# Will this change to a Trainium2 kernel pass its check?

The kernel runs 3 model parts in a row (fnetl, yuan, dsdec) on the 8 cores of one Trainium2 chip. It is written with Tile and Bass and kept as a source tree under src/, which a build step joins into one file. The check builds it, runs it in the instruction-level simulator with the race detector on, and compares the outputs with a reference. The source before the change passes.

## The change

~~~diff
--- a/src/dsdec/stage_cache.py
+++ b/src/dsdec/stage_cache.py
@@ -42,7 +42,7 @@
         m3, cos = a["M3"][:64, 0:64], a["TURN3"][:64, 0:1]
         dve.tick(nc.vector.scalar_tensor_tensor(m3, a["CB"][:64, IDENT : IDENT + 64], cos, a["M3"][:64, 64:128], ALU.mult, ALU.add))
         jobs = [(a["WUKT"][:, h, :], [a["WUK"][:, k, 128 * h : 128 * h + 128] for k in range(KC)], 128) for h in range(2)]
-        turn_tiles(kit, s, range(7), jobs + sequence_jobs(kit, b) + sequence_jobs(kit, then, range(count)), until="WG3:2")
+        turn_tiles(kit, s, range(7), jobs + sequence_jobs(kit, b) + sequence_jobs(kit, then, range(count)), until="WU3:2")
         s.last()
         s.ends(pe, *a.get("WUK", "CB", f"LAT{b}", f"ROT{b}", f"LAT{then}"))
         s.ends(act, *a.get("WUKT", f"LATT{b}", f"ROTT{b}", f"LATT{then}"))
--- a/src/yuan/stage_ffn.py
+++ b/src/yuan/stage_ffn.py
@@ -9,7 +9,7 @@
     count, up_from = FT[m][1], 64 if FT[m][1] <= 64 else 0
     gate, up = (kit.arena.bank(bank, T) for bank in BANKS[m % 4])
     return gate[:count, :], up[up_from : up_from + count, :]
-def products(kit, m, *quarters):
+def products(kit, m, *quarters, began=None):
     a, (first, count), per = kit.arena, FT[m], KD // 4
     for quarter in quarters:
         half, at = quarter // 2, per * (quarter % 2)
@@ -20,14 +20,15 @@
                     out, a[f"{name}{half}"][:, k, first : first + count], got[:, :, k, :],
                     start=quarter == 0 and k == 0, stop=quarter == 3 and k == at + per - 1,
                 )
+                if began:
+                    began, _ = None, began(ins)
     return ins
 def first(kit):
     pe = kit.pe
     with kit.section("yuan_ffn_first") as s:
-        pe.hold(kit.nc.sync, pe.tick(products(kit, 0, 0)))
-        products(kit, 0, 1)
-        for m in range(1, 4):
-            ins = products(kit, m, 0, 1)
+        for m in range(4):
+            ins = products(kit, m, 0, 1, began=lambda first: pe.tick(first) if m == 0 else None)
+        pe.hold(kit.nc.sync, 1)
         pe.hold(kit.nc.gpsimd, pe.tick(ins))
         kit.pool.tick(kit.nc.gpsimd.nop())
         s.last()
@@ -63,7 +64,7 @@
         s.ends(act, a["GT"])
         s.ends(dve, *a.get("GT", "RATE"))
         s.ends(pe, *a.get("IN0", "IN1", "GATE0", "UP0", "GATE1", "UP1"))
-        kit.stream.feed(until="WU3:0", after=(pe, full))
+        kit.stream.feed(until="WG3:1", after=(pe, full))
         nc.scalar.preload_act_table_set(norm.TABLES)
         def product(blocks, outs):
             for m, out in zip(blocks, outs):
~~~

## Review

The diff changes products and first in src/yuan/stage_ffn.py, and moves two stream limits, to WG3:1 and WU3:2. This look opens src/yuan/stage_ffn.py from its first line: which tiles and banks do the products use, what did the old tick and hold order, and who waits on that count?

~~~text
$ cat -n src/yuan/stage_ffn.py | sed -n '1,80p'
1	from concourse import mybir
2	from src.common import evacuate, norm
3	from src.common.layout import cols
4	from src.yuan.config import FT, KD, LATE, ROWS, T
5	SILU, MULT = mybir.ActivationFunctionType.Silu, mybir.AluOpType.mult
6	BANKS = ((4, 5), (6, 7), (0, 1), (2, 3))
7	SHORT = FT[-1][1]
8	def outputs(kit, m):
9	    count, up_from = FT[m][1], 64 if FT[m][1] <= 64 else 0
10	    gate, up = (kit.arena.bank(bank, T) for bank in BANKS[m % 4])
11	    return gate[:count, :], up[up_from : up_from + count, :]
12	def products(kit, m, *quarters):
13	    a, (first, count), per = kit.arena, FT[m], KD // 4
14	    for quarter in quarters:
15	        half, at = quarter // 2, per * (quarter % 2)
16	        got = a[f"IN{half}"][:].rearrange("p r (k t) -> p r k t", k=KD // 2)
17	        for k in range(at, at + per):
18	            for out, name in zip(outputs(kit, m), ("GATE", "UP")):
19	                ins = kit.nc.tensor.matmul(
20	                    out, a[f"{name}{half}"][:, k, first : first + count], got[:, :, k, :],
21	                    start=quarter == 0 and k == 0, stop=quarter == 3 and k == at + per - 1,
22	                )
23	    return ins
24	def first(kit):
25	    pe = kit.pe
26	    with kit.section("yuan_ffn_first") as s:
27	        pe.hold(kit.nc.sync, pe.tick(products(kit, 0, 0)))
28	        products(kit, 0, 1)
29	        for m in range(1, 4):
30	            ins = products(kit, m, 0, 1)
31	        pe.hold(kit.nc.gpsimd, pe.tick(ins))
32	        kit.pool.tick(kit.nc.gpsimd.nop())
33	        s.last()
34	        s.ends(pe, *kit.arena.get("IN0", "GATE0", "UP0"))
35	        s.ends_all(pe)
36	def run(kit, aside):
37	    nc, a, pe, act, dve = kit.nc, kit.arena, kit.pe, kit.act, kit.dve
38	    with kit.section("yuan_ffn") as s:
39	        made = []
40	        kit.stream.feed(until="GCR")
41	        kit.stream.hold(nc.tensor, "GATE1:0", "UP1:0")
42	        for m in range(4):
43	            products(kit, m, 2)
44	        kit.stream.hold(nc.tensor, "GATE1:1", "UP1:1")
45	        for m, (_, count) in enumerate(FT):
46	            if m >= 4:
47	                dve.hold(nc.tensor, made[m - 4])
48	                products(kit, m, 0, 1, 2)
49	            full = pe.tick(products(kit, m, 3))
50	            (gate, up), scaled, gated = outputs(kit, m), a["GT"][:count, m % 2], a["SG"][:count, m % 2, :]
51	            pe.hold(nc.vector, full)
52	            rate = a["RATE"][:count].rearrange("p r t -> p (r t)")
53	            over = dve.tick(nc.vector.tensor_tensor(scaled[:, 0, :], gate, rate, MULT))
54	            dve.tick(nc.vector.tensor_tensor(scaled[:, 1, :], up, rate, MULT))
55	            dve.hold(nc.scalar, over)
56	            act.hold(nc.vector, act.tick(nc.scalar.activation(gated, scaled[:, 0, :], SILU)))
57	            dve.chain()
58	            if m == len(FT) - 1:
59	                nc.vector.tensor_tensor(a["HID"][64 : 64 + count, m, :], gated, scaled[:, 1, :], MULT)
60	            made.append(dve.tick(nc.vector.tensor_tensor(a["HID"][:count, m, :], gated, scaled[:, 1, :], MULT)))
61	            if m == 3:
62	                kit.stream.aside(nc.scalar, aside, 0)
63	        s.ends(act, a["GT"])
64	        s.ends(dve, *a.get("GT", "RATE"))
65	        s.ends(pe, *a.get("IN0", "IN1", "GATE0", "UP0", "GATE1", "UP1"))
66	        kit.stream.feed(until="WU3:0", after=(pe, full))
67	        nc.scalar.preload_act_table_set(norm.TABLES)
68	        def product(blocks, outs):
69	            for m, out in zip(blocks, outs):
70	                for k in range(len(FT) - 1):
71	                    if m == 0:
72	                        dve.hold(nc.tensor, made[k])
73	                    nc.tensor.matmul(out, a["WDN"][:, k, cols(m)], a["HID"][:, k, :], start=k == 0, stop=False)
74	            if blocks[0] == 0:
75	                dve.hold(nc.tensor, made[-1])
76	            return [
77	                nc.tensor.matmul(out, a["WDN"][half, len(FT) - 1, cols(m)], a["HID"][half, len(FT) - 1, :], start=False, stop=True)
78	                for half, m, out in zip((slice(0, SHORT), slice(64, 64 + SHORT)), blocks, outs)
79	            ]
80	        def last_rows(part):
~~~

Line 27 of src/yuan/stage_ffn.py held sync on a tick after quarter 0 of block 0; the hunk ticks a first matmul and holds the literal 1. This grep for the definitions of tick, hold, chain, feed, ends and section follows those calls: in which files are they set?

~~~text
$ grep -rnE 'def (tick|hold|chain|feed|ends|ends_all|last|section|aside|begin|reset|turn_tiles|sequence_jobs)\b' src
src/common/section.py:13:    def ends(self, line, *tensors):
src/common/section.py:15:    def ends_all(self, *lines):
src/common/section.py:23:    def last(self):
src/common/kit.py:19:    def section(self, name):
src/common/lines.py:6:    def tick(self, instruction):
src/common/lines.py:10:    def hold(self, engine, count=None):
src/common/lines.py:12:    def chain(self):
src/common/stream.py:22:    def feed(self, size=None, *, until=None, after=None, window=None):
src/common/stream.py:31:    def aside(self, engine, loads, lane):
src/common/stream.py:56:    def hold(self, engine, *keys):
src/dsdec/stage_cache.py:7:def turn_tiles(kit, s, banks, jobs, **fed):
src/dsdec/stage_cache.py:51:def sequence_jobs(kit, b, which=range(KC + 1)):
~~~

The grep placed feed, aside and the stream's hold in src/common/stream.py at lines 22 to 56, and tick and the line's hold in src/common/lines.py. This look opens src/common/stream.py: how far does feed issue for a given until, on which queue, and what wait does after add?

~~~text
$ cat -n src/common/stream.py | sed -n '1,75p'
1	from collections import namedtuple
2	RING = 7
3	Load = namedtuple("Load", "key target dst src")
4	Ticket = namedtuple("Ticket", "section sem value")
5	def kilobytes(load):
6	    return load.dst.free_nbytes() / 1024
7	class Stream:
8	    def __init__(self, tc):
9	        self.nc = tc.nc
10	        self.sems = [tc.alloc_semaphore(f"stream_{i}") for i in range(RING)]
11	        self.counts = [0] * RING
12	        self.turn = 0
13	        self.section = None
14	        self.group = []
15	        self.pending, self.tickets = [], {}
16	        self.sides = [tc.alloc_semaphore(f"stream_side{i}") for i in range(2)]
17	    def enter(self, section):
18	        self.section, self.counts = section, [0] * RING
19	    def plan(self, *lists):
20	        for loads in lists:
21	            self.pending += loads
22	    def feed(self, size=None, *, until=None, after=None, window=None):
23	        if after:
24	            after[0].hold(self.nc.sync, after[1])
25	        if until:
26	            size = sum(map(kilobytes, self.pending[: 1 + max(i for i, x in enumerate(self.pending) if x.key == until)]))
27	        while self.pending and size >= kilobytes(self.pending[0]) - 0.01:
28	            load = self.pending.pop(0)
29	            size -= kilobytes(load)
30	            self.start(load, window)
31	    def aside(self, engine, loads, lane):
32	        for load in loads:
33	            engine.dma_start(load.dst, load.src).then_inc(self.sides[lane], 16)
34	        for load in loads:
35	            self.section.at(self.sides[lane], 16 * len(loads), (load.target,))
36	            self.tickets[load.key] = [Ticket(self.section, self.sides[lane], 16 * len(loads))]
37	    def start(self, load, window=None):
38	        engine = self.nc.sync
39	        if self.group and self.group[-1].key != load.key:
40	            self.close()
41	        i = self.turn % RING
42	        for before in (RING, window):
43	            j = (self.turn - before) % RING if before else i
44	            if before and not self.group and self.counts[j]:
45	                engine.wait_ge(self.sems[j], self.counts[j])
46	        engine.dma_start(load.dst, load.src).then_inc(self.sems[i], 16)
47	        self.counts[i] += 16
48	        self.group.append(load)
49	    def close(self):
50	        if self.group:
51	            i = self.turn % RING
52	            self.section.at(self.sems[i], self.counts[i], {id(load.target): load.target for load in self.group}.values())
53	            self.tickets.setdefault(self.group[0].key, []).append(Ticket(self.section, self.sems[i], self.counts[i]))
54	            self.group = []
55	            self.turn += 1
56	    def hold(self, engine, *keys):
57	        self.close()
58	        for ticket in (t for key in keys for t in self.tickets[key]):
59	            if ticket.section is self.section:
60	                engine.wait_ge(ticket.sem, ticket.value)
~~~

Lines 22-47 of src/common/stream.py showed that feed pops pending loads through the last entry with the until key, all on sync, and that after puts one wait on sync before them. The grep placed tick and hold in src/common/lines.py: what does tick return, and does the literal 1 equal the first tick of a section?

~~~text
$ cat -n src/common/lines.py | sed -n '1,40p'
1	class Line:
2	    def __init__(self, tc, engine, name):
3	        self.engine = engine
4	        self.sem = tc.alloc_semaphore(f"line_{name}")
5	        self.n = 0
6	    def tick(self, instruction):
7	        instruction.then_inc(self.sem, 1)
8	        self.n += 1
9	        return self.n
10	    def hold(self, engine, count=None):
11	        engine.wait_ge(self.sem, self.n if count is None else count)
12	    def chain(self):
13	        self.engine.wait_ge(self.sem, self.n)
~~~

The stream walk depends on the order of the pending loads. This grep follows those keys and the names WG3 and WU3 from the diff: where are they queued, placed, fed and held?

~~~text
$ grep -rnE 'WG3|WU3|\bWG\b|\bWU\b|"WG|"WU[^K]|stream\.(plan|feed|enter)|yuan_ffn_first|stage_ffn' src
src/schedule.py:6:from src.dsdec import stage_ffn as dsdec_ffn
src/schedule.py:10:from src.fnetl import stage_ffn, stage_norm, stage_rows
src/schedule.py:14:from src.yuan import stage_ffn as yuan_ffn
src/schedule.py:22:    kit.stream.plan(
src/schedule.py:47:        stage_ffn.odd(kit)
src/schedule.py:51:        stage_ffn.even_up(kit)
src/schedule.py:55:        stage_ffn.even_down(kit)
src/common/section.py:10:        self.kit.stream.enter(self)
src/common/plan.py:57:    "WU1": ("D", 0, (128, 8, 512), bf),
src/common/plan.py:113:    "WG3": ("A", 0, (128, 16, 684), bf),
src/common/plan.py:114:    "WU3": ("A", 21888, (128, 16, 684), bf),
src/common/plan.py:132:    "WUV": ("H", 2048, (128, 4, 256), bf),
src/fnetl/stage_rows.py:11:        kit.stream.feed(until="WU1:0")
src/fnetl/stage_rows.py:27:        kit.stream.feed(until="TABF", after=(pool, pool.tick(nc.gpsimd.nop())))
src/fnetl/stage_ffn.py:28:            ins = nc.tensor.matmul(sums[:, m : m + 1], a["WU1"][:, k, cols(m)], column[:, k : k + 1], start=k == 0, stop=k == KD - 1)
src/fnetl/stage_ffn.py:37:            ins = nc.tensor.matmul(a.bank(banks[m], ALL), a["WU1"][:, k, cols(m)], got[:, :, k, :], start=k == 0, stop=k == KD - 1)
src/fnetl/stage_ffn.py:73:        kit.stream.feed(until="CSN", after=(pe, 2))
src/fnetl/stage_ffn.py:83:        s.ends(pe, *a.get("IN0", "H1", "WU1", "WD1", "VECB"))
src/fnetl/stage_ffn.py:91:        kit.stream.feed(until="WV", after=(pe, 2))
src/fnetl/stage_ffn.py:95:        s.ends(pe, *a.get("IN1", "WU1"))
src/fnetl/stage_ffn.py:106:        kit.stream.feed(until="LAT2", after=(pe, 1))
src/fnetl/loads.py:16:    out += layout.load(kit, "WU1", "fnetl_w_m0up", 2) + [constants.load_of(kit, "TABF", constants.tables())]
src/fnetl/stage_norm.py:4:from src.fnetl import stage_ffn
src/fnetl/stage_norm.py:18:        count, rate = norm.centered(kit, full, banks, sums, vec(kit, "fnetl_g_b0"), tokens=HALF, meanwhile=lambda: stage_ffn.even_down_ahead(kit, 0, 4))
src/fnetl/stage_norm.py:21:        folds = FoldHalves(kit, ("WQ", range(stage_ffn.FIRST_FOLDS)))
src/fnetl/stage_norm.py:23:            stage_ffn.even_down_ahead(kit, 4, stage_ffn.AHEAD)
src/fnetl/stage_norm.py:24:            folds.steps(stage_ffn.FIRST_FOLDS)
src/dsdec/stage_out.py:7:        kit.stream.feed(until="WD30:1", after=(kit.pool, kit.pool.tick(nc.gpsimd.nop())))
src/dsdec/stage_out.py:18:                w = a["WUV"][:, k, 128 * head : 128 * head + 128]
src/dsdec/stage_out.py:33:        s.ends(pe, *a.get("CB", "GC", "GCT", "WUV", "WO3", "MX3"))
src/dsdec/stage_cache.py:22:            kit.stream.feed(**fed, after=(pe, pe.n))
src/dsdec/stage_cache.py:45:        turn_tiles(kit, s, range(7), jobs + sequence_jobs(kit, b) + sequence_jobs(kit, then, range(count)), until="WG3:2")
src/dsdec/stage_ffn.py:26:            outs = (gates[m // 3][:count, m % 3, :], "WG3"), (ups[m // 3][at : at + count, m % 3, :], "WU3")
src/dsdec/stage_ffn.py:78:        s.ends(pe, *a.get("X3T", "GO0", "GO1", "CB", "SQ3", "ONES_B", "WG3", "WU3", "HID3", "WD30", "WD31"))
src/dsdec/stage_attend.py:97:        kit.stream.feed(until="WU3:3", after=(kit.pool, kit.pool.tick(nc.gpsimd.nop())))
src/dsdec/loads.py:22:    return out + [latent(kit, "WUV", "dsdec_w_uv"), Load("GCR", a["GCR"], a["GCR"][:, :], ins["dsdec_g_c"][:].unsqueeze(0).to_broadcast([3, 512]))]
src/dsdec/loads.py:25:    out = layout.paired(layout.load(kit, "WG3", "dsdec_w_gate", 4), layout.load(kit, "WU3", "dsdec_w_up", 4))
src/yuan/stage_ffn.py:26:    with kit.section("yuan_ffn_first") as s:
src/yuan/stage_ffn.py:40:        kit.stream.feed(until="GCR")
src/yuan/stage_ffn.py:66:        kit.stream.feed(until="WU3:0", after=(pe, full))
(41 lines in all)
~~~

src/common/lines.py tick returns the running line count, so whether 1 is that count depends on a reset not shown there. The second grep placed WG3 and WU3 in region A at src/common/plan.py:113-114. This look reads that table: which tiles share the bytes of region A, and where do the IN, GATE and UP tiles lie?

~~~text
$ cat -n src/common/plan.py | sed -n '50,129p'
50	    "PS": ("A", 34432, (128, 2, 8, 80), bf),
51	    "PX": ("W8", 0, (128, 8, 80), bf),
52	    "TABF": ("C", 8768, (128, 316), f32),
53	    "VECR": ("C", 10816, (128, 128), bf),
54	    "CSN": ("C", 11584, (80, 2, 4, 64), bf),
55	    "Y0R": ("W11", 2048, (128, 1024), bf),
56	    "H1": ("C", 12800, (128, 4, 640), bf),
57	    "WU1": ("D", 0, (128, 8, 512), bf),
58	    "WD1": ("D", 8192, (128, 4, 1024), bf),
59	    "FOLD": ("H", 0, (128, 4, 256), bf),
60	    "VS": ("W1", 0, (128, 8, 80), f32),
61	    "CV": ("W2", 0, (128, 8, 80), f32),
62	    "SQ": ("W2", 2560, (128, 8, 80), bf),
63	    "X1B0": ("W2", 3840, (128, 8, 40), bf),
64	    "X1B1": ("W2", 4480, (128, 8, 40), bf),
65	    "VB": ("W7", 0, (128, 8, 80), bf),
66	    "Y0T": ("W8", 0, (128, 8, 80), bf),
67	    "SUME": ("C", 17920, (128, 8, 320), bf),
68	    "CVE": ("C", 7680, (128, 8, 40), f32),
69	    "SQE": ("C", 8960, (128, 8, 40), bf),
70	    "VBE": ("C", 9600, (128, 8, 40), bf),
71	    "VSE": ("C", 10240, (128, 8, 40), f32),
72	    "SUM0": ("H", 2048, (128, 8, 320), bf),
73	    "SUM1": ("H", 7168, (128, 8, 320), bf),
74	    "OUT0": ("OUT", 0, (128, 8, 320), bf),
75	    "OUT1": ("OUT", 5120, (128, 8, 320), bf),
76	    "IN0": ("IN", 0, (128, 8, 320), bf),
77	    "IN1": ("IN", 5120, (128, 8, 320), bf),
78	    "GATE0": ("A", 0, (128, 8, 688), bf),
79	    "UP0": ("A", 11008, (128, 8, 688), bf),
80	    "GATE1": ("A", 22016, (128, 8, 688), bf),
81	    "UP1": ("A", 33024, (128, 8, 688), bf),
82	    "WQ": ("B", 0, (128, 16, 256), bf),
83	    "WK": ("B", 8192, (128, 16, 256), bf),
84	    "WV": ("B", 16384, (128, 16, 256), bf),
85	    "WO": ("B", 24576, (128, 2, 2048), bf),
86	    "WDN": ("C", 0, (128, 6, 2048), bf),
87	    "ZR": ("W12", 0, (128, 8, 40), bf),
88	    "LNZ": ("K", 5472, (128, 80), f32),
89	    "RATEZ": ("W9", 0, (128, 8, 40), f32),
90	    "CRS": ("W1", 0, (128, 2, 320), f32),
91	    "GZ": ("C", 2560, (128, 8, 320), bf),
92	    "GZC": ("C", 7680, (128, 8, 320), bf),
93	    "PTT": ("D", 0, (128, 2, 3, 320), bf),
94	    "V": ("D", 3840, (128, 3, 256), bf),
95	    "P": ("D", 5376, (128, 2, 3, 320), bf),
96	    "QK": ("D", 9216, (128, 4, 320), bf),
97	    "AB0": ("D", 11776, (128, 2, 2, 320), bf),
98	    "AB1": ("W6", 0, (128, 2, 2, 320), bf),
99	    "MIX": ("D", 14336, (128, 2, 320), bf),
100	    "X2": ("W1", 0, (128, 16, 40), f32),
101	    "GT": ("W2", 0, (128, 2, 2, 320), bf),
102	    "RATE": ("W7", 0, (128, 8, 40), f32),
103	    "SQ2": ("W2", 2560, (128, 16, 40), bf),
104	    "H2T0": ("W2", 3840, (128, 8, 40), bf),
105	    "H2T1": ("W2", 4480, (128, 8, 40), bf),
106	    "HID": ("W6", 0, (128, 6, 320), bf),
107	    "SG": ("W9", 0, (128, 2, 320), bf),
108	    "Y1T": ("W8", 0, (128, 8, 40, 2), bf),
109	    "Y1R": ("W11", 0, (80, 1024), bf),
110	    "XM": ("W11", 0, (128, 16, 24), bf),
111	    "P240": ("W7", 0, (128, 8, 24), bf),
112	    "P241": ("W7", 384, (128, 8, 24), bf),
113	    "WG3": ("A", 0, (128, 16, 684), bf),
114	    "WU3": ("A", 21888, (128, 16, 684), bf),
115	    "WD30": ("C", 0, (128, 6, 1024), bf),
116	    "WD31": ("C", 12288, (128, 6, 1024), bf),
117	    "LATT0": ("B", 0, (128, 4, 1024), bf),
118	    "LATT1": ("B", 8192, (128, 4, 1024), bf),
119	    "LATT2": ("B", 16384, (128, 4, 1024), bf),
120	    "ROTT0": ("B", 24576, (128, 1024), bf),
121	    "ROTT1": ("B", 26624, (128, 1024), bf),
122	    "ROTT2": ("B", 28672, (128, 1024), bf),
123	    "WQ3": ("D", 0, (128, 16, 384), bf),
124	    "WKV": ("W14", 0, (128, 16, 72), bf),
125	    "LAT0": ("F", 0, (128, 8, 512), bf),
126	    "LAT1": ("F", 8192, (128, 8, 512), bf),
127	    "LAT2": ("F", 16384, (128, 8, 512), bf),
128	    "ROT0": ("F", 24576, (128, 8, 64), bf),
129	    "ROT1": ("F", 25600, (128, 8, 64), bf),
~~~

The grep placed the loads of WG3 and WU3 at src/dsdec/loads.py:25, built by paired and load with 4 parts each. This look reads that file: in which order do the loads of WG3, WU3 and their neighbours stand, and what comes between WU3:0 and WG3:1?

~~~text
$ cat -n src/dsdec/loads.py | sed -n '1,45p'
1	from src.common import layout
2	from src.common.stream import Load
3	from src.dsdec.config import D, FT, KC, TILES
4	def sequence(kit, b):
5	    a, ins = kit.arena, kit.ins
6	    whole = ins["dsdec_lat_past"][b].rearrange("(p t) c -> p t c", t=TILES)
7	    out = [Load(f"ROT{b}", a[f"ROT{b}"], a[f"ROT{b}"][:], ins["dsdec_rot_past"][b].rearrange("(p t) c -> p t c", t=TILES))]
8	    return out + [Load(f"LAT{b}", a[f"LAT{b}"], a[f"LAT{b}"][:, t : t + 4], whole[:, t : t + 4]) for t in (0, 4)]
9	def angles(kit):
10	    t, out = kit.arena["TURN3"], []
11	    for c, name in enumerate(("dsdec_cos", "dsdec_sin")):
12	        out += [Load("TURN3", t, t[32 * h : 32 * h + 32, c : c + 1], kit.ins[name][:, :].rearrange("o e -> e o")) for h in range(2)]
13	    return out
14	def latent(kit, place, name):
15	    return Load(place, kit.arena[place], kit.arena[place][:], kit.ins[name][:, :, :].rearrange("(k p) h e -> p k (h e)", k=KC))
16	def keys(kit):
17	    return layout.load(kit, "WKV", "dsdec_w_kv")
18	def first(kit):
19	    a, ins, out = kit.arena, kit.ins, []
20	    out += sequence(kit, 0) + angles(kit) + [latent(kit, "WUK", "dsdec_w_uk")] + sequence(kit, 1)
21	    out += layout.load(kit, "WQ3", "dsdec_w_q")
22	    return out + [latent(kit, "WUV", "dsdec_w_uv"), Load("GCR", a["GCR"], a["GCR"][:, :], ins["dsdec_g_c"][:].unsqueeze(0).to_broadcast([3, 512]))]
23	def rest(kit):
24	    a, ins = kit.arena, kit.ins
25	    out = layout.paired(layout.load(kit, "WG3", "dsdec_w_gate", 4), layout.load(kit, "WU3", "dsdec_w_up", 4))
26	    src = ins["dsdec_w_o"]
27	    out[6:6] = [Load("WO3", a["WO3"], a["WO3"][:, h, :], src[128 * h : 128 * h + 128, :]) for h in range(2)]
28	    src, half = ins["dsdec_w_down"], D // 2
29	    return out + [
30	        Load(f"WD3{part}:{m}", a[f"WD3{part}"], a[f"WD3{part}"][:count, m, :], src[first : first + count, half * part : half * part + half])
31	        for part in range(2) for m, (first, count) in enumerate(FT)
32	    ]
~~~

src/dsdec/loads.py:25 pairs the four parts of WG3 and WU3 (paired likely alternates), and line 27 inserts WO3 at index 6. src/common/plan.py:78-81 and 113-114 put GATE0 to UP1 and WG3, WU3 in region A. The src/common/section.py that the grep named is next: what do ends, last and at wait for, and what resets line counts?

~~~text
$ cat -n src/common/section.py | sed -n '1,70p'
1	class Section:
2	    def __init__(self, kit, name):
3	        self.kit, self.done, self.freed = kit, {}, set()
4	        self.guard = kit.tc.tile_critical(name=name, done=self.done)
5	    def __enter__(self):
6	        for line in self.kit.lines:
7	            line.n = 0
8	        self.kit.arena.touched.clear()
9	        self.kit.arena.used.clear()
10	        self.kit.stream.enter(self)
11	        self.guard.__enter__()
12	        return self
13	    def ends(self, line, *tensors):
14	        self.at(line.sem, line.n, tensors)
15	    def ends_all(self, *lines):
16	        for line in lines:
17	            self.ends(line, *(self.kit.arena.banks[i] for i in sorted(self.kit.arena.touched - self.freed)))
18	    def frees(self, line, *banks):
19	        self.freed |= set(banks)
20	        self.ends(line, *(self.kit.arena.banks[i] for i in banks))
21	    def at(self, sem, value, tensors):
22	        self.done.setdefault((sem, value), []).extend(t[:] for t in tensors)
23	    def last(self):
24	        for line in self.kit.lines:
25	            if line.n:
26	                line.chain()
27	                line.tick(line.engine.nop())
28	                self.at(line.sem, line.n, ())
29	    def __exit__(self, *exc):
30	        self.kit.stream.close()
31	        listed = {t.name for tensors in self.done.values() for t in tensors}
32	        missing = {name for name in self.kit.arena.used if self.kit.arena.placed[name].name not in listed}
33	        assert exc[0] or not missing, f"done= leaves out {sorted(missing)}: the section would drain"
34	        for line in self.kit.lines:
35	            assert exc[0] or not line.n or (line.sem, line.n) in self.done, "last() is missing"
36	        return self.guard.__exit__(*exc)
~~~

The WG3:2 hunk lies in turn_tiles' caller in src/dsdec/stage_cache.py, and the grep showed the feed at its line 22 with after taken from pe.n. This look reads the file: where in the job loop is feed placed, on what count does it wait, and can sync block what the jobs need?

~~~text
$ cat -n src/dsdec/stage_cache.py | sed -n '1,62p'
1	from concourse import mybir
2	from src.common.constants import IDENT, TURN_D
3	from src.common.layout import cols
4	from src.dsdec.config import KC, TILES
5	ALU, BF = mybir.AluOpType, mybir.dt.bfloat16
6	FED_AFTER = 3
7	def turn_tiles(kit, s, banks, jobs, **fed):
8	    nc, a, pe = kit.nc, kit.arena, kit.pe
9	    left = []
10	    for n, (dst, tiles, rows) in enumerate(jobs):
11	        if n >= len(banks):
12	            line, count = left[n - len(banks)]
13	            line.hold(nc.tensor, count)
14	        width = 128 * len(tiles)
15	        out = a.bank(banks[n % len(banks)], width, rows=rows, dtype=BF)
16	        for j, tile in enumerate(tiles):
17	            ins = nc.tensor.transpose(out[:, 128 * j : 128 * j + 128], tile, a["CB"][:, :128])
18	        line, engine = (kit.dve, nc.vector) if n % 2 else (kit.act, nc.scalar)
19	        copy = nc.vector.tensor_copy if n % 2 else nc.scalar.copy
20	        pe.hold(engine, pe.tick(ins))
21	        if fed and n == FED_AFTER:
22	            kit.stream.feed(**fed, after=(pe, pe.n))
23	        left.append((line, line.tick(copy(dst, out))))
24	        if n >= len(jobs) - len(banks):
25	            s.frees(line, banks[n % len(banks)])
26	def turn(kit, b, banks, first=0):
27	    a, pe, act, dve = kit.arena, kit.pe, kit.act, kit.dve
28	    with kit.section(f"dsdec_turn{b}") as s:
29	        turn_tiles(kit, s, banks, sequence_jobs(kit, b, range(first, KC + 1)))
30	        s.last()
31	        s.ends(pe, *a.get(f"LAT{b}", f"ROT{b}", "CB"))
32	        s.ends(act, *a.get(f"LATT{b}", f"ROTT{b}"))
33	        s.ends(dve, *a.get(f"LATT{b}", f"ROTT{b}"))
34	        s.ends_all(pe, act, dve)
35	def run(kit, b, then, count):
36	    nc, a, pe, act, dve = kit.nc, kit.arena, kit.pe, kit.act, kit.dve
37	    with kit.section("dsdec_prepare") as s:
38	        nc.vector.memset(a["QP"][:], 0.0)
39	        turn = nc.vector.tensor_scalar_mul(a["M3"][:64, 64:128], a["CB"][:64, TURN_D : TURN_D + 64], a["TURN3"][:64, 1:2])
40	        dve.tick(turn)
41	        dve.chain()
42	        m3, cos = a["M3"][:64, 0:64], a["TURN3"][:64, 0:1]
43	        dve.tick(nc.vector.scalar_tensor_tensor(m3, a["CB"][:64, IDENT : IDENT + 64], cos, a["M3"][:64, 64:128], ALU.mult, ALU.add))
44	        jobs = [(a["WUKT"][:, h, :], [a["WUK"][:, k, 128 * h : 128 * h + 128] for k in range(KC)], 128) for h in range(2)]
45	        turn_tiles(kit, s, range(7), jobs + sequence_jobs(kit, b) + sequence_jobs(kit, then, range(count)), until="WG3:2")
46	        s.last()
47	        s.ends(pe, *a.get("WUK", "CB", f"LAT{b}", f"ROT{b}", f"LAT{then}"))
48	        s.ends(act, *a.get("WUKT", f"LATT{b}", f"ROTT{b}", f"LATT{then}"))
49	        s.ends(dve, *a.get("WUKT", "QP", "M3", "TURN3", f"LATT{b}", f"ROTT{b}", f"LATT{then}"))
50	        s.ends_all(pe, act, dve)
51	def sequence_jobs(kit, b, which=range(KC + 1)):
52	    a, jobs = kit.arena, []
53	    for k in which:
54	        if k < KC:
55	            jobs.append((a[f"LATT{b}"][:, k, :], [a[f"LAT{b}"][:, t, cols(k)] for t in range(TILES)], 128))
56	        else:
57	            jobs.append((a[f"ROTT{b}"][:64, :], [a[f"ROT{b}"][:, t, :] for t in range(TILES)], 64))
58	    return jobs
~~~

WU3:2 now starts earlier into region A, where src/common/plan.py:113-114 place WG3 and WU3. This grep asks which further tiles of the plan share region A, how paired and load order the parts, and which line counters a section resets in src/common and src/schedule.py.

~~~text
$ grep -rnE '\("A", |def paired|def load\b|zip\(|f"\{(name|place|key)\}:|\.n = 0|yuan_ffn|with_section|dsdec_cache|stage_cache|stage_attend|loads\.(rest|first)|dsdec_loads' src
src/schedule.py:4:from src.dsdec import loads as dsdec_loads
src/schedule.py:5:from src.dsdec import stage_attend, stage_cache, stage_out, stage_queries
src/schedule.py:14:from src.yuan import stage_ffn as yuan_ffn
src/schedule.py:23:        fnetl_loads.plan(kit), yuan_loads.plan(kit), yuan_loads.gate_up(kit, 0)[2:], dsdec_loads.sequence(kit, 2),
src/schedule.py:24:        yuan_loads.gate_up(kit, 1), yuan_loads.down(kit), dsdec_loads.first(kit), dsdec_loads.rest(kit),
src/schedule.py:70:        stage_cache.turn(kit, 2, (4, 7, 5, 6))
src/schedule.py:77:        yuan_ffn.first(kit)
src/schedule.py:80:    yuan_ffn.run(kit, dsdec_loads.keys(kit))
src/schedule.py:85:    stage_cache.run(kit, 0, 1, 3)
src/schedule.py:89:    stage_cache.turn(kit, 1, (6, 7), first=3)
src/schedule.py:90:    stage_attend.run(kit, lambda s: stage_finish.summed(kit, s, 0))
src/common/evacuate.py:13:        for m, out, count in zip(pair, outs, full):
src/common/section.py:7:            line.n = 0
src/common/lines.py:5:        self.n = 0
src/common/plan.py:42:    "X": ("A", 0, (128, 5, 512), bf),
src/common/plan.py:43:    "CD": ("A", 5120, (128, 4, 1024), bf),
src/common/plan.py:44:    "SD": ("A", 13312, (128, 4, 1024), bf),
src/common/plan.py:45:    "CT": ("A", 21504, (80, 2, 2, 640), bf),
src/common/plan.py:47:    "CTT": ("A", 26624, (128, 5, 320), bf),
src/common/plan.py:48:    "PT": ("A", 29824, (128, 4, 2, 160), bf),
src/common/plan.py:49:    "XH": ("A", 32384, (80, 2, 512), bf),
src/common/plan.py:50:    "PS": ("A", 34432, (128, 2, 8, 80), bf),
src/common/plan.py:78:    "GATE0": ("A", 0, (128, 8, 688), bf),
src/common/plan.py:79:    "UP0": ("A", 11008, (128, 8, 688), bf),
src/common/plan.py:80:    "GATE1": ("A", 22016, (128, 8, 688), bf),
src/common/plan.py:81:    "UP1": ("A", 33024, (128, 8, 688), bf),
src/common/plan.py:113:    "WG3": ("A", 0, (128, 16, 684), bf),
src/common/plan.py:114:    "WU3": ("A", 21888, (128, 16, 684), bf),
src/common/layout.py:4:def load(kit, place, name, pieces=1, first=0):
src/common/layout.py:8:    keys = [f"{place}:{i}" for i in range(pieces)] if pieces > 1 else [place]
src/common/layout.py:11:        for key, i in zip(keys, range(0, blocks, step))
src/common/layout.py:13:def paired(first, second):
src/common/layout.py:14:    return [one for pair in zip(first, second) for one in pair]
src/build.py:158:def load(name):
src/fnetl/stage_ffn.py:53:        for m, out in zip(blocks, outs):
src/fnetl/dft.py:35:        for count, (_, blocks) in zip(turned, CT_BANKS):
src/dsdec/stage_ffn.py:33:                for m_, x in zip(halves, x4):
src/dsdec/stage_ffn.py:40:                for m_, x in zip(halves, x4):
src/yuan/stage_ffn.py:18:            for out, name in zip(outputs(kit, m), ("GATE", "UP")):
src/yuan/stage_ffn.py:26:    with kit.section("yuan_ffn_first") as s:
(44 lines in all)
~~~

The three reads showed section.py:6-7 zeroing the counts, src/dsdec/stage_cache.py:21-22 feeding behind pe.n, and region A holding WG3 and WU3 after GATE0 to UP1 (plan.py:78-81). The earlier feed list was cut at 40 lines. This grep asks which calls feed, hold or wait on sync, including any later until key.

~~~text
$ grep -rnE 'stream\.(feed|hold|aside|enter)|\.sync\b' src
src/schedule.py:104:            store(kit, nc.sync, i)
src/schedule.py:109:    for half, engine in enumerate((nc.scalar, nc.sync)):
src/common/section.py:10:        self.kit.stream.enter(self)
src/common/stream.py:24:            after[0].hold(self.nc.sync, after[1])
src/common/stream.py:38:        engine = self.nc.sync
src/common/constants.py:42:    kit.stream.aside(engine, loads, 1)
src/common/constants.py:54:    kit.stream.hold(nc.vector, "MASKS")
src/common/constants.py:62:    kit.stream.hold(nc.tensor, "VECR")
src/fnetl/stage_rows.py:11:        kit.stream.feed(until="WU1:0")
src/fnetl/stage_rows.py:14:        kit.stream.aside(nc.scalar, [constants.own_masks(kit, rank * 128), Load("XH", a["XH"], a["XH"][:], rows)], 0)
src/fnetl/stage_rows.py:27:        kit.stream.feed(until="TABF", after=(pool, pool.tick(nc.gpsimd.nop())))
src/fnetl/stage_ffn.py:52:            kit.stream.hold(nc.tensor, f"WD1:{i}")
src/fnetl/stage_ffn.py:73:        kit.stream.feed(until="CSN", after=(pe, 2))
src/fnetl/stage_ffn.py:91:        kit.stream.feed(until="WV", after=(pe, 2))
src/fnetl/stage_ffn.py:106:        kit.stream.feed(until="LAT2", after=(pe, 1))
src/fnetl/dft.py:12:    kit.stream.hold(nc.tensor, "CT")
src/fnetl/dft.py:27:    nc, a, pe, act, dve, hold = kit.nc, kit.arena, kit.pe, kit.act, kit.dve, kit.stream.hold
src/dsdec/stage_out.py:7:        kit.stream.feed(until="WD30:1", after=(kit.pool, kit.pool.tick(nc.gpsimd.nop())))
src/dsdec/stage_cache.py:22:            kit.stream.feed(**fed, after=(pe, pe.n))
src/dsdec/stage_attend.py:97:        kit.stream.feed(until="WU3:3", after=(kit.pool, kit.pool.tick(nc.gpsimd.nop())))
src/yuan/stage_ffn.py:27:        pe.hold(kit.nc.sync, pe.tick(products(kit, 0, 0)))
src/yuan/stage_ffn.py:40:        kit.stream.feed(until="GCR")
src/yuan/stage_ffn.py:41:        kit.stream.hold(nc.tensor, "GATE1:0", "UP1:0")
src/yuan/stage_ffn.py:44:        kit.stream.hold(nc.tensor, "GATE1:1", "UP1:1")
src/yuan/stage_ffn.py:62:                kit.stream.aside(nc.scalar, aside, 0)
src/yuan/stage_ffn.py:66:        kit.stream.feed(until="WU3:0", after=(pe, full))
src/yuan/stage_ffn.py:87:        kit.stream.hold(nc.tensor, "WDN")
src/yuan/stage_finish.py:18:        kit.stream.feed(until="WD31:5", after=(pe, warm.pad(kit, 5, 24)), window=3)
src/yuan/prepare.py:14:                kit.stream.hold(nc.scalar, place)
~~~

The grep listed sync holds and feeds; after WU3:0 at src/yuan/stage_ffn.py:66 come stage_cache.py:22, stage_attend.py:97, stage_out.py:7 and stage_finish.py:18, none keyed to a popped load. One hazard stays open: WU3:2 fills A bytes earlier. Do the opening lines of src/common/plan.py, cited by the region search, show regions overlapping A?

~~~text
$ cat -n src/common/plan.py | sed -n '1,49p'
1	from concourse import mybir
2	bf, f32 = mybir.dt.bfloat16, mybir.dt.float32
3	REGIONS = {
4	    "K": 7552,
5	    "A": 44032,
6	    "B": 32768,
7	    "C": 24576,
8	    "D": 16384,
9	    "F": 27648,
10	    "H": 12288,
11	    "OUT": 10240,
12	    "IN": 10240,
13	    "W1": 2560,
14	    "W2": 6144,
15	    "W6": 4864,
16	    "W7": 1280,
17	    "W8": 1280,
18	    "W9": 1664,
19	    "W11": 4096,
20	    "W12": 768,
21	    "W13": 1920,
22	    "W14": 2304,
23	}
24	PLACES = {
25	    "CB": ("K", 0, (128, 444), bf),
26	    "ONES_B": ("K", 1280, (128, 128), bf),
27	    "ZEROS": ("K", 4960, (128, 256), bf),
28	    "IDF": ("K", 1536, (128, 128), f32),
29	    "VECB": ("K", 2048, (128, 108), bf),
30	    "YGA": ("K", 2272, (128, 16), f32),
31	    "EPS": ("K", 2336, (128, 1), f32),
32	    "TURN3": ("K", 2368, (128, 2), bf),
33	    "COS2": ("K", 2400, (128, 320), bf),
34	    "SIN2": ("K", 3040, (128, 320), bf),
35	    "M3": ("K", 3680, (128, 128), bf),
36	    "STAT": ("K", 4064, (128, 64), f32),
37	    "LNR": ("K", 4320, (128, 160), f32),
38	    "GCR": ("K", 4960, (3, 512), bf),
39	    "QP": ("K", 5984, (128, 5, 3, 32), bf),
40	    "IMW": ("K", 6944, (128, 2, 128), bf),
41	    "MASKS": ("K", 7488, (128, 3), f32),
42	    "X": ("A", 0, (128, 5, 512), bf),
43	    "CD": ("A", 5120, (128, 4, 1024), bf),
44	    "SD": ("A", 13312, (128, 4, 1024), bf),
45	    "CT": ("A", 21504, (80, 2, 2, 640), bf),
46	    "X1R": ("C", 0, (128, 2, 8, 40), f32),
47	    "CTT": ("A", 26624, (128, 5, 320), bf),
48	    "PT": ("A", 29824, (128, 4, 2, 160), bf),
49	    "XH": ("A", 32384, (80, 2, 512), bf),
~~~

The last read shows regions listed with separate sizes, A having 44032 bytes, and no region declared inside another there; actual allocation was not read. What Tile adds at section entry also stays unread. Does the changed kernel pass?

## Verdict

1. The change moves WG3:1 into yuan_ffn and WU3:1-2's end into dsdec_prepare, and lets sync leave yuan_ffn_first after one matmul. 2. Region A: WG3:1 is 4 x 684 x 2 = 5472 bytes at 5472, inside GATE0 (plan.py:78,113). The feed waits for full, the tick of the last block's products (stage_ffn.py:49,66). PE products precede that tick. Closed. 3. WU3:2 starts at 21888 + 2 x 5472 = 32832 and ends at 38304, over GATE1 and UP1. Sync waits for a dsdec_prepare PE tick (stage_cache.py:20-22), after yuan_ffn's products on PE; line 65 also lists both tiles. Closed for those readers. 4. Queue: pairing puts WU3:2 sixth, before WO3 inserted at index 6 (loads.py:25-27), so the keys stay pending and WO3 is not advanced. Ring waits are on earlier loads (stream.py:42-46); no cycle found. 5. Early hold: section.py:6-7 zeroes counts, so the first matmul's tick is 1 and the literal matches; the next tick is 2, as before. Matmul order and start/stop flags are unchanged. Sync leaves earlier, and loads through GCR have no after wait (line 40). yuan_ffn_first reads IN0, GATE0 and UP0; GATE1 starts at 22016, where UP0 ends. 6. Weighing most, still open: Tile's entry waits and clearing, unread. The wait has the same count and engine but now covers only the first matmul; the loads through GCR do not write IN0, GATE0 or UP0, so likely no new race. Outcome: passes.

Forecast: passes.

## The check

~~~text
tile_stack_fnetl_yuan_dsdec.py: 40 modules, 2145 lines
Relative error of output 0 in the simulator: 3.311e-03
Relative error of output 1 in the simulator: 6.543e-03
Relative error of output 2 in the simulator: 7.509e-03
1 passed
~~~

## What the pass rests on

The check passed, with relative errors 3.311e-03, 6.543e-03 and 7.509e-03, which does not show what protects WG3:1. Its bytes lie in GATE0 (src/common/plan.py:78,113), and the feed line's after puts a wait on full ahead of the loads. Without that wait, does the race detector report the loads of WG3:0, WU3:0 and WG3:1 against the PE reads?

The after=(pe, full) of the feed in yuan_ffn makes sync wait until the last block's products are done before it starts WG3:0, WU3:0 and WG3:1. WG3:0 and WG3:1 cover the first 10944 bytes of region A, where GATE0 lies, and blocks 4 and 5 still read GATE0 in this section. Without the wait, the ring waits of the stream order the loads behind earlier loads, not behind these matmuls. The kernel should fail with a data race between the WG3 loads and the reads of GATE0.

~~~diff
--- a/src/yuan/stage_ffn.py
+++ b/src/yuan/stage_ffn.py
@@ -64,7 +64,7 @@
         s.ends(act, a["GT"])
         s.ends(dve, *a.get("GT", "RATE"))
         s.ends(pe, *a.get("IN0", "IN1", "GATE0", "UP0", "GATE1", "UP1"))
-        kit.stream.feed(until="WG3:1", after=(pe, full))
+        kit.stream.feed(until="WG3:1")
         nc.scalar.preload_act_table_set(norm.TABLES)
         def product(blocks, outs):
             for m, out in zip(blocks, outs):
~~~

Data race: the detector likely raises RaceCondition for a sync DMA into WG3 or WU3 against a PE matmul reading the GATE or UP tile on the same bytes of region A, in yuan_ffn.

~~~text
tile_stack_fnetl_yuan_dsdec.py: 40 modules, 2145 lines
E   concourse.bass_interp.WorkerRaceCondition: Worker process crashed during simulation: 1 (exit code 1), 3 (exit code 1), 4 (exit code 1), 5 (exit code 1), 7 (exit code 1)
E   Worker 1 raised bass_rust.RaceCondition: Single-core race (core 0)
E   READ(timed_kernel/GATE1_110) without proper synchronization with prior op WRITE(timed_kernel/WU3_123) that updates stream_4 to 96, but this READ only waited on stream_4 >= 64. The prior op is SDMA packets on HWDGE queue of SP (qSPDynamicHW) engines 0,1,2,3,4,5,6,7,8,9,10,11,12,13,14,15 (#53 on engine 0).
E   Prior Instruction I-2353 :  SP DMACopy wait:S[stream_4]>=80 out=[dt.bfloat16@timed_kernel/WU3_123_set:[[10944, 128], [684, 4], [1, 684]]] in=[dt.bfloat16@dsdec_w_up_set:[[684, 128], [87552, 4], [1, 684]]] queue=qSPDynamicHW mode=Copy oob_is_err=True cce_op=AluOpType.bypass single_packet=False ant_dge_precooked=True  update:S[stream_4]+=16 layer=timed_kernel
E   Current Instruction I-2165 :  PE Matmult wait:S[DMAHOSTGEN2_88]>=64 out=[dt.float32@bank4_set:[[512, 128], [1, 320]]] in=[dt.bfloat16@timed_kernel/IN1_730_set:[[2560, 128], [320, 8], [1, 40]], dt.bfloat16@timed_kernel/GATE1_110_set:[[5504, 128], [1, 128]]] start_tensor_calc=False stop_tensor_calc=False tile_size=(128, 128) tile_position=(0, 0)  layer=timed_kernel
E   Prior WRITE AP: PhysicalAccessPattern(ap=[[10944, 128], [684, 4], [1, 684]], offset=0, dtype=dt.bfloat16, dynamic_ap_info=None, memref='timed_kernel/WU3_123', memsetref='timed_kernel/WU3_123_set', shape_register=None, bass_ap=None)
E   Current READ AP: PhysicalAccessPattern(ap=[[5504, 128], [1, 128]], offset=0, dtype=dt.bfloat16, dynamic_ap_info=None, memref='timed_kernel/GATE1_110', memsetref='timed_kernel/GATE1_110_set', shape_register=None, bass_ap=None)
E   Shadow view of prior WRITE:1123
E   Shadow view of current READ:1130
E   Prior Instruction Traceback:
E     File "test_sim_stack_fnetl_yuan_dsdec.py", line 1161, in test_tile_stack_fnetl_yuan_dsdec
E       _rtest()
E     File "test_sim_stack_fnetl_yuan_dsdec.py", line 867, in test_tile_stack_fnetl_yuan_dsdec
E       _ret = tile_stack_fnetl_yuan_dsdec_kernel(tc, ins, outs)
E     File "src/main.py:5, in tile_stack_fnetl_yuan_dsdec_kernel
E       schedule__run(tc, ins, outs)
E     File "src/schedule.py:27, in schedule__run
E       schedule__yuan(kit)
E     File "src/schedule.py:80, in schedule__yuan
E       yuan_stage_ffn__run(kit, dsdec_loads__keys(kit))
E     File "src/yuan/stage_ffn.py:67, in yuan_stage_ffn__run
E       kit.stream.feed(until="WG3:1")
E     File "src/common/stream.py:30, in feed
E       self.start(load, window)
E     File "src/common/stream.py:46, in start
E       engine.dma_start(load.dst, load.src).then_inc(self.sems[i], 16)
E   Current Instruction Traceback:
E     File "test_sim_stack_fnetl_yuan_dsdec.py", line 1161, in test_tile_stack_fnetl_yuan_dsdec
E       _rtest()
E     File "test_sim_stack_fnetl_yuan_dsdec.py", line 867, in test_tile_stack_fnetl_yuan_dsdec
E       _ret = tile_stack_fnetl_yuan_dsdec_kernel(tc, ins, outs)
E     File "src/main.py:5, in tile_stack_fnetl_yuan_dsdec_kernel
E       schedule__run(tc, ins, outs)
E     File "src/schedule.py:27, in schedule__run
E       schedule__yuan(kit)
E     File "src/schedule.py:80, in schedule__yuan
E       yuan_stage_ffn__run(kit, dsdec_loads__keys(kit))
E     File "src/yuan/stage_ffn.py:44, in yuan_stage_ffn__run
E       yuan_stage_ffn__products(kit, m, 2)
E     File "src/yuan/stage_ffn.py:19, in yuan_stage_ffn__products
E       ins = kit.nc.tensor.matmul(
E   caused by RuntimeError: in instruction I-2165: OpDebugInfo(OpDebugInfoData { op_name: None, tensorizer_id: None, filename: Some("tile_stack_fnetl_yuan_dsdec.py"), lineno: Some(1916), bass_funcname: Some("yuan_stage_ffn__products"), kernel_name: Some("test_tile_stack_fnetl_yuan_dsdec:timed_kernel"), 
E   (The other workers' errors are in this exception's `raised`, and on stderr.)
1 failed
~~~

## Why

In src/yuan/stage_ffn.py the feed's after=(pe, full) puts a wait on sync, for the tick of the last block's products, ahead of WG3:0, WU3:0 and the added WG3:1, whose bytes lie in GATE0. The changed kernel passed; with that wait removed, worker 1 raised RaceCondition for a load into WU3 on stream_4 against a quarter-2 matmul reading GATE1. The load, at offset 0, is WU3:0, which this feed already started before the change, so the run does not isolate WG3:1, WU3:2 or the earlier sync hold. The try's text had named WG3 and GATE0 as the pair. In these runs, this feed's loads over bytes of the GATE and UP tiles passed behind the wait on full, and one of them raced once it was removed.

Read before the verdict: src/yuan/stage_ffn.py:1-80, src/common/stream.py:1-75, src/common/lines.py:1-40, src/common/plan.py:50-129, src/dsdec/loads.py:1-45, src/common/section.py:1-70, src/dsdec/stage_cache.py:1-62, src/common/plan.py:1-49.
